# Will this change to a Trainium2 kernel pass its check?

The kernel runs 3 model parts in a row (gemma, jetmoe, whisper) on the 8 cores of one Trainium2 chip. It is written with Tile and Bass and kept as a source tree under src/, which a build step joins into one file. The check builds it, runs it in the instruction-level simulator with the race detector on, and compares the outputs with a reference. The source before the change passes.

## The change

~~~diff
--- a/src/schedule.py
+++ b/src/schedule.py
@@ -1,6 +1,6 @@
 from src.common.handover import in_place, to_everyone
 from src.common.order import Warm, look_back
-from src.gemma.config import NT
+from src.gemma.config import NG, NT
 from src.gemma.order_attention import attention_half
 from src.gemma.down import output_columns, store as store_gemma
 from src.gemma.plan import place_output
@@ -19,30 +19,30 @@
     background, before_x, cross_half, first_norm, first_residual, mlp_half as whisper_mlp, queries, self_attention,
 )
 from src.whisper.plan import open_exchange, place_first, place_late, place_middle, place_small, place_x
-def early_pieces(j, end, window=1):
+def early_pieces(j, end, parts=1):
     first = len(j.ring.slots)
     add_slots(j, end)
-    load_ring(j, first, end, window=window, parts=4)
+    load_ring(j, first, end, window=2, parts=parts)
 def gemma(g, j):
     attention_half(g)
     place_gates(j)
     load_gates(j)
     first_units(g)
     other_units(g, 1)
-    j.pieces = weight_pieces(j.ins)
-    place_ring(j)
-    early_pieces(j, 2)
     other_units(g, 2)
 def gemma_to_jetmoe(g, j):
     place_output(g)
     j.x = in_place(g.out_all, D_JETMOE)
+    j.pieces = weight_pieces(j.ins)
+    place_ring(j)
+    look_back(g.nc, [g.hid[NT - 1, NG - 1]])
     early_pieces(j, 3)
     down_tile(g, 0)
     first_part(j)
-    early_pieces(j, 5, window=8)
+    early_pieces(j, 5)
     down_tile(g, 1)
     second_part(j)
-    early_pieces(j, EARLY)
+    early_pieces(j, EARLY, parts=4)
     down_tile(g, 2)
     third_part(j)
     down_tile(g, 3, lambda: fourth_part(j))
~~~

## Review

The diff changes early_pieces, place_ring, weight_pieces and look_back in src/schedule.py. Where are these names, add_slots, load_ring and EARLY defined and called in src/?

~~~text
$ grep -rnE 'early_pieces|place_ring|weight_pieces|look_back|add_slots|load_ring|EARLY|\.hid\b' src
src/jetmoe/down.py:16:        k, SUMS.one(k.bank[b:], slot), w, k.hid[:, fb, :],
src/jetmoe/down.py:78:        (p.full[3], 1): [k.hid, *slots],
src/jetmoe/config.py:30:EARLY = 7
src/jetmoe/plan.py:31:def place_ring(k):
src/jetmoe/plan.py:33:def add_slots(k, end):
src/jetmoe/plan.py:61:    k.hid = k.map.tile("routed", "hid", [P, NF, CAP])
src/jetmoe/routed.py:64:        src, dst, sg = SUMS.of_bank(k.bank[b], fs.stop - fs.start), k.hid[:, fs, :], k.sg[:, fs, :]
src/jetmoe/routed.py:82:    done = {(p.started, 1): [k.hid, *k.bank, *slots], (p.upped, N_BANKS): [k.sg, k.hT]}
src/jetmoe/loads.py:17:def load_ring(k, first, end, **how):
src/jetmoe/loads.py:23:def weight_pieces(ins):
src/whisper/mlp.py:28:            out=k.hid[:, m, :], in_=k.pre[:, m, :], func=AF.Gelu_apprx_tanh, bias=k.upGB[:, m, 1:2], scale=1.0
src/whisper/mlp.py:59:        (summed, 3): [k.hid, k.w_down, *dn],
src/whisper/mlp.py:66:            dn[b][:, j - lo, :], lhsT=k.w_down[:, m, j::NK], rhs=k.hid[:, m, :], start=m == 0 and j == lo,
src/whisper/order.py:1:from src.common.order import Background, look_back
src/whisper/order.py:147:    look_back(k.nc, [k.x_landing, *k.w_qkv, *k.w_ck, *k.mem[:4], k.w_oO, k.w_oC, k.rowsB, k.rowsO, k.b_up])
src/whisper/plan.py:82:    k.hid = m.tile("late2", "hid", [P, NM, T])
src/schedule.py:2:from src.common.order import Warm, look_back
src/schedule.py:9:from src.jetmoe.config import D as D_JETMOE, EARLY, LAST, OWN, RING, TB, batch_columns
src/schedule.py:10:from src.jetmoe.loads import load_gates, load_ring, weight_pieces
src/schedule.py:15:from src.jetmoe.plan import add_slots, place_gates, place_last_bank, place_ring
src/schedule.py:22:def early_pieces(j, end, window=1):
src/schedule.py:24:    add_slots(j, end)
src/schedule.py:25:    load_ring(j, first, end, window=window, parts=4)
src/schedule.py:32:    j.pieces = weight_pieces(j.ins)
src/schedule.py:33:    place_ring(j)
src/schedule.py:34:    early_pieces(j, 2)
src/schedule.py:39:    early_pieces(j, 3)
src/schedule.py:42:    early_pieces(j, 5, window=8)
src/schedule.py:45:    early_pieces(j, EARLY)
src/schedule.py:69:    look_back(g.nc, [g.out_all[NT - 1]])
src/schedule.py:70:    add_slots(j, RING)
src/schedule.py:71:    load_ring(j, EARLY, RING)
src/schedule.py:78:    load_ring(j, RING, None)
src/gemma/order_mlp.py:9:    k.hid = {}
src/gemma/order_mlp.py:37:    k.ex_hid = k.net.open(k.hid.values(), sends=12, lanes=5)
src/gemma/down.py:11:    pairs = [(k.hid[t, g][:, r, j, :], k.w_down[9 * r + 3 * g + j]) for r, g, j in ORDER]
src/gemma/mlp.py:46:    k.ex_hid.everyone(k.hid[t, g][:], src[:], **slots(2)).wait()
src/gemma/plan.py:68:        k.hid.update({(t, g): k.map.tile(f"hid{t}", f"hid{t}{g}", [P, N_CORES, 3, P]) for g in range(NG)})
src/common/order.py:17:def look_back(nc, tiles):
~~~

The grep gave load_ring at src/jetmoe/loads.py:17, weight_pieces at 23, place_ring at src/jetmoe/plan.py:31, add_slots at 33, look_back at src/common/order.py:17 and EARLY = 7. What does load_ring do with window and parts, on which queues?

~~~text
$ cat -n src/jetmoe/loads.py | sed -n '1,60p'
1	import concourse.bass as bass
2	from src.common.stream import Load, by_partition, by_tile, whole
3	from src.common.types import P, POOL, ts
4	from src.jetmoe.config import DOWN, N_PIECES, OWN, PIECE, QOWN, TB
5	def load_gates(k):
6	    loads = [whole(k.gates, by_tile(k.ins["gates"])), whole(k.gT16, by_partition(k.ins["g_m"]))]
7	    k.stream.section("jetmoe_gates", loads)
8	def load_shared(k):
9	    slices = [(k.ws[:, n], by_partition(k.ins[name])) for n, name in enumerate(("w_sg", "w_su"))]
10	    loads = [Load([k.ws], slices), whole(k.wsd, by_partition(k.ins["w_sd"]))]
11	    k.stream.section("jetmoe_shared", loads, window=(0, 2))
12	def load_own_gates(k):
13	    first = k.index.on(k.nc.scalar) * QOWN
14	    k.stream.aside(
15	        k.nc.scalar, [(k.gates_own[b::TB, :], k.ins["gates"][bass.ds(first + P * b, QOWN), :]) for b in range(TB)]
16	    )
17	def load_ring(k, first, end, **how):
18	    k.stream.section(f"ring{first}", [k.ring.feed(first, k.pieces[first:end], **how)])
19	def keep_own_rows(k):
20	    for _, rank in k.net.topology.arms(POOL):
21	        for b in range(TB):
22	            k.nc.gpsimd.dma_start(out=k.sx[OWN + b : P : TB, :], in_=k.x[b][ts(rank, QOWN), :])
23	def weight_pieces(ins):
24	    pieces = []
25	    for name in ("w_gate", "w_up"):
26	        v = ins[name][:, :, :].rearrange("o (p j) f -> p (o j f)", p=P)
27	        pieces += [(v[:, ts(c, PIECE)], (PIECE,)) for c in range(N_PIECES)]
28	    v = ins["w_down"][:, :, :].rearrange("o (fb p) d -> p (o fb) d", p=P)
29	    pieces += [(v[:, r : r + nr, c * P : (c + nc) * P], (nr, nc * P)) for r, nr, c, nc in DOWN]
30	    return pieces
~~~

The same grep placed place_ring at src/jetmoe/plan.py:31 and add_slots at line 33. Which map regions hold the ring, and which tiles lie in them?

~~~text
$ cat -n src/jetmoe/plan.py | sed -n '1,70p'
1	from src.common.arena import Space
2	from src.common.ring import Ring
3	from src.common.types import F32, I32, N_CORES, P
4	from src.jetmoe.config import (
5	    BATCHES, CAP, D, DSL, E, FSJ, FSL, IN_SBUF, ND, NF, N_BANKS, OWN, PIECE, RING, T, TB, batch_width,
6	)
7	def place_gates(k):
8	    k.gates = k.map.tile("gates", "gates", [P, TB, E])
9	    k.gT16 = k.map.tile("gates", "gT16", [P, ND])
10	def place_early(k):
11	    m: Space = k.map
12	    k.ws = m.tile("shared", "ws", [P, 2, ND, FSL])
13	    k.wsd = m.tile("shared", "wsd", [P, FSJ, DSL])
14	    k.gates_own = m.tile("early", "gates_own", [OWN, E])
15	    k.lower = m.tile("early", "lower", [P, P])
16	    k.iota1 = m.tile("early", "iota1", [P, CAP], F32)
17	    k.before = m.tile("early", "before", [P, E + 1])
18	    k.pair = m.tile("early", "pair", [P, OWN])
19	    k.is_mine = m.tile("early", "is_mine", [P, E], F32)
20	    k.total = m.tile("early", "total", [P, E])
21	    k.gT = m.tile("early", "gT", [P, ND], F32)
22	    k.pos1 = m.tile("early", "pos1", [P, TB, E], F32)
23	    k.pick = m.tile("early", "pick", [P, TB, CAP])
24	    k.starts = m.tile("early", "starts", [1, E + 1], I32)
25	    k.weigh = m.tile("early", "weigh", [P, 2, OWN])
26	    k.groups = m.tile("early", "groups", [P, N_CORES + 1])
27	    k.limit = m.tile("early", "limit", [N_CORES + 1, 1], F32)
28	    k.flag = m.tile("early", "flag", [1, 1], I32)
29	    k.ssq = m.tile("early", "ssq", [P, TB], F32)
30	    k.rstd = m.tile("early", "rstd", [P, TB], F32)
31	def place_ring(k):
32	    k.ring = Ring(k.sems, RING)
33	def add_slots(k, end):
34	    for n in range(len(k.ring.slots), end):
35	        k.ring.slots.append(k.map.tile(f"slot{n}", f"slot{n}", [P, PIECE]))
36	def place_start(k):
37	    m = k.map
38	    k.xT = m.tile("xT", "xT", [P, ND, T])
39	    k.sx = m.tile("rows", "sx", [P, D])
40	    k.hT = m.tile("rows", "hT", [P, ND, CAP])
41	    k.hsT = m.tile("rows", "hsT", [P, 2, T])
42	    k.s_send = m.tile("rows", "s_send", [P, TB, DSL])
43	    k.slot_rstd = m.tile("rows", "slot_rstd", [P, CAP], F32)
44	    k.hs_last = m.tile("rows", "hs_last", [P, FSL])
45	    k.sg_last = m.tile("rows", "sg_last", [P, FSL], F32)
46	    k.bank = [None, *(m.bank("all", [P, 512], turn=i) for i in range(1, N_BANKS))]
47	def place_last_bank(k):
48	    k.bank[0] = k.map.bank("all", [P, 512])
49	def place_experts(k):
50	    m = k.map
51	    k.hs_all = m.tile("hs_all", "hs_all", [P, FSJ, T])
52	    k.y_recv = [m.tile("arrive", f"y_recv{i}", [P, 2, batch_width(i)]) for i in range(len(BATCHES))]
53	    k.near, k.far = [], []
54	    for i, in_sbuf in enumerate(IN_SBUF):
55	        n, rows = batch_width(i), T - in_sbuf * OWN
56	        k.near.append(m.tile("near", f"near{i}", [P, in_sbuf // 2, n]))
57	        k.far.append([k.nc.dram_tensor(f"far{i}", [rows, n], k.near[i].dtype)] if rows else [])
58	    k.sg = m.tile("sg", "sg", [P, NF, CAP], F32)
59	def place_routed(k):
60	    k.map.free("xT")
61	    k.hid = k.map.tile("routed", "hid", [P, NF, CAP])
62	    k.yw = k.map.tile("routed", "yw", [P, ND, 2, N_CORES, 16])
63	def place_send(k):
64	    k.map.free("shared")
65	    k.y_send = [k.map.tile("send", f"y_send{i}", [P, 2, batch_width(i)]) for i in range(len(BATCHES))]
66	def open_exchange(k, *hand_over):
67	    landing = [k.hs_all, k.sx[0:OWN, :], *k.y_recv, *k.near, *(far for fars in k.far for far in fars), *hand_over]
68	    k.ex = k.net.open(landing, sends=3 + 2 * len(BATCHES) + len(hand_over) * 2, lanes=7)
~~~

The listings of loads.py and plan.py showed that load_ring hands its keyword arguments on to k.ring.feed and that add_slots appends to k.ring.slots. The ring code is likely under src/common. What does look_back at src/common/order.py:17 do to the tiles it is given?

~~~text
$ cat -n src/common/order.py | sed -n '1,60p'
1	from concourse import mybir
2	from src.common.types import P
3	def run(steps, count=None):
4	    while count is None or count > 0:
5	        try:
6	            next(steps)
7	        except StopIteration:
8	            return
9	        if count is not None:
10	            count -= 1
11	def start_after(tc, what, earlier, reason="keep bulk loads out of the exchange's way"):
12	    data = mybir.DependencyInfo(mybir.DependencyClass.Sync, mybir.DependencyReason.DATA)
13	    tc.add_manual_dep(what, earlier.ins.name, data, reason=reason)
14	def ignore(tc, later, earlier, reason):
15	    for one in earlier:
16	        tc.declare_no_dep(later.ins, one.ins, reason=reason)
17	def look_back(nc, tiles):
18	    nc.sync.keepalive_nop([nc.sync.lower_ap(tile[:]) for tile in tiles])
19	WIDTH = 512
20	def make_zeros(k, region):
21	    zeros = k.map.tile(region, "zeros", [P, WIDTH])
22	    k.nc.vector.memset(zeros[:], 0.0)
23	    return zeros
24	class Warm:
25	    def __init__(self, k, zeros, place=None):
26	        self.k, self.zeros = k, zeros
27	        self.place = place or (lambda bank: k.map.bank(bank, [P, WIDTH]))
28	    def __call__(self, count, bank):
29	        out, zeros = self.place(bank), self.zeros
30	        for _ in range(count):
31	            self.k.nc.tensor.matmul(out[:], zeros[:, 0:P], zeros[:], start=True, stop=True)
32	class Background:
33	    def __init__(self, k, units, needs):
34	        self.k, self.units, self.needs = k, units, needs
35	        self.evacuate, self.pending = None, ""
36	        self.loads = []
37	    def run(self, names, load=True):
38	        for name in names.split():
39	            assert not self.pending or not self.needs(name, self.pending), (name, self.pending)
40	            after = self.units.pop(name)()
41	            self.settle()
42	            self.evacuate, self.pending = after, name
43	            if self.loads and load:
44	                self.k.stream.behind([self.loads.pop(0)], self.k.last)
45	    def settle(self):
46	        if self.evacuate:
47	            self.evacuate()
48	        self.evacuate, self.pending = None, ""
~~~

load_ring passes window and parts to k.ring.feed, Ring is imported from src/common/ring.py, and look_back is a keepalive_nop on nc.sync reading its tiles. What do feed and the ring's counts do with window=2, parts=1 and parts=4?

~~~text
$ cat -n src/common/ring.py | sed -n '1,70p'
1	from dataclasses import dataclass
2	@dataclass
3	class Feed:
4	    ring: "Ring"
5	    first: int
6	    sources: list
7	    window: int = None
8	    parts: int = 1
9	    def listed(self):
10	        return self.ring.holding(self.first, self.first + len(self.sources))
11	    def load(self, sync):
12	        ring = self.ring
13	        for i, (src, shape) in enumerate(self.sources, self.first):
14	            if i >= ring.count:
15	                sync.wait_ge(ring.freed, i - ring.count + 1)
16	            size = 1
17	            for extent in shape:
18	                size *= extent
19	            dst = ring.slots[i % ring.count][:, 0:size]
20	            if len(shape) == 2:
21	                dst = dst.rearrange("p (a d) -> p a d", a=shape[0])
22	            step = dst.shape[1] // self.parts
23	            for at in range(0, dst.shape[1], step):
24	                if self.window and len(ring.dues) >= self.window:
25	                    sync.wait_ge(*ring.dues[-self.window])
26	                sem = ring.due(i)
27	                sync.dma_start(out=dst[:, at : at + step], in_=src[:, at : at + step]).then_inc(sem, 16)
28	class Ring:
29	    def __init__(self, sems, count):
30	        self.count, self.slots = count, []
31	        self.fed = sems.many("fed", count)
32	        self.freed = sems.one("freed")
33	        self.counts = [0] * count
34	        self.dues = []
35	        self.complete = {}
36	    def holding(self, first, end):
37	        return [self.slots[i % self.count] for i in range(first, min(end, first + self.count))]
38	    def feed(self, first, sources, window=None, parts=1):
39	        return Feed(self, first, sources, window, parts)
40	    def due(self, i):
41	        n = i % self.count
42	        self.counts[n] += 16
43	        self.complete[i] = self.fed[n], self.counts[n]
44	        self.dues.append(self.complete[i])
45	        return self.fed[n]
46	    def take(self, engine, i):
47	        engine.wait_ge(*self.complete[i])
48	        return self.slots[i % self.count]
49	class Signals:
50	    def __init__(self):
51	        self.owed = []
52	    def __call__(self, instruction, *sems):
53	        queue = [*self.owed, *sems]
54	        if queue:
55	            instruction.then_inc(queue[0], 1)
56	        self.owed = queue[1:]
57	class Blocks:
58	    def __init__(self, ring, engine, first, count, per_piece):
59	        self.ring, self.engine, self.first, self.per_piece = ring, engine, first, per_piece
60	        self.left, self.pieces = [per_piece] * count, []
61	    def at(self, n, width):
62	        i, at = divmod(n, self.per_piece)
63	        while len(self.pieces) <= i:
64	            self.pieces.append(self.ring.take(self.engine, self.first + len(self.pieces)))
65	        return self.pieces[i][:, at * width : (at + 1) * width]
66	    def used(self, n):
67	        i = n // self.per_piece
68	        self.left[i] -= 1
69	        return [] if self.left[i] else [self.ring.freed]
~~~

Ring.feed's result goes to k.stream.section, and Load comes from src/common/stream.py. How does section choose queues, windows and semaphores for a load, and what does it wait for?

~~~text
$ cat -n src/common/stream.py | sed -n '1,80p'
1	from dataclasses import dataclass
2	from src.common.order import start_after
3	from src.common.steps import critical
4	from src.common.types import P
5	N_SEMS = 24
6	@dataclass
7	class Load:
8	    tiles: list
9	    pieces: list
10	def by_partition(ap):
11	    rest = " ".join("abc"[: len(ap.shape) - 1])
12	    return ap.rearrange(f"(p k) {rest} -> p k {rest}", p=P)
13	def by_tile(ap):
14	    rest = " ".join("abc"[: len(ap.shape) - 1])
15	    return ap.rearrange(f"(t p) {rest} -> p t {rest}", p=P)
16	def as_row(ap):
17	    return ap.rearrange("(o n) -> o n", o=1)
18	def in_steps(tile, src, step):
19	    return Load([tile], [(tile[:, i : i + step], src[:, i : i + step]) for i in range(0, tile.shape[1], step)])
20	def whole(tile, src):
21	    return Load([tile], [(tile[:], src)])
22	class Stream:
23	    def __init__(self, tc, sems):
24	        self.tc, self.nc, self.sems = tc, tc.nc, sems
25	        self.turns = sems.many("load", N_SEMS)
26	        self.began = sems.one("stream_began")
27	        self.turn = 0
28	    def _listed(self, load, counts, done):
29	        for dst, src in load.pieces:
30	            sem = self.turns[self.turn % N_SEMS]
31	            self.turn += 1
32	            counts[sem] = counts.get(sem, 0) + 16
33	            done.setdefault((sem, counts[sem]), []).extend(load.tiles)
34	            yield sem, counts[sem], dst, src
35	    def section(self, name, loads, after=None, window=None):
36	        counts, done, queue = {}, {}, []
37	        for load in loads:
38	            if isinstance(load, Load):
39	                queue.extend(self._listed(load, counts, done))
40	            else:
41	                done.setdefault((self.began, 1), []).extend(load.listed())
42	                queue.append(load)
43	        sync, landed = self.nc.sync, []
44	        with critical(self, name, done) as section:
45	            if after is not None:
46	                start_after(self.tc, section, after)
47	            if (self.began, 1) in done:
48	                sync.nop().then_inc(self.began, 1)
49	            for item in queue:
50	                if not isinstance(item, tuple):
51	                    item.load(sync)
52	                    continue
53	                sem, value, dst, src = item
54	                if window and len(landed) >= max(window):
55	                    sync.wait_ge(*landed[-window[1]])
56	                if len(landed) >= N_SEMS:
57	                    sync.wait_ge(*landed[-N_SEMS])
58	                sync.dma_start(out=dst, in_=src).then_inc(sem, 16)
59	                landed.append((sem, value))
60	    def behind(self, pieces, earlier):
61	        for n, (dst, src) in enumerate(pieces):
62	            load = self.nc.sync.dma_start(out=dst, in_=src)
63	            if n == 0:
64	                start_after(self.tc, load.ins, earlier)
65	    def aside(self, engine, pieces):
66	        for dst, src in pieces:
67	            engine.dma_start(out=dst, in_=src)
~~~

The first grep showed look_back, add_slots and load_ring also at src/schedule.py:69-78. What stands around gemma and gemma_to_jetmoe, and which regions does this file lay out for the slots?

~~~text
$ cat -n src/schedule.py | sed -n '20,99p'
20	)
21	from src.whisper.plan import open_exchange, place_first, place_late, place_middle, place_small, place_x
22	def early_pieces(j, end, window=1):
23	    first = len(j.ring.slots)
24	    add_slots(j, end)
25	    load_ring(j, first, end, window=window, parts=4)
26	def gemma(g, j):
27	    attention_half(g)
28	    place_gates(j)
29	    load_gates(j)
30	    first_units(g)
31	    other_units(g, 1)
32	    j.pieces = weight_pieces(j.ins)
33	    place_ring(j)
34	    early_pieces(j, 2)
35	    other_units(g, 2)
36	def gemma_to_jetmoe(g, j):
37	    place_output(g)
38	    j.x = in_place(g.out_all, D_JETMOE)
39	    early_pieces(j, 3)
40	    down_tile(g, 0)
41	    first_part(j)
42	    early_pieces(j, 5, window=8)
43	    down_tile(g, 1)
44	    second_part(j)
45	    early_pieces(j, EARLY)
46	    down_tile(g, 2)
47	    third_part(j)
48	    down_tile(g, 3, lambda: fourth_part(j))
49	    begin_start(j)
50	    turn_half(j, 0, 0)
51	    last_share(g)
52	    gather(j, 0)
53	    output_columns(g, 2)
54	    turn_half(j, 0, 1)
55	    gather(j, 1)
56	    turn_half(j, 1, 0)
57	    output_columns(g, 3)
58	    place_last_bank(j)
59	    turn_half(j, 1, 1)
60	    shared_tile(j, 0)
61	    gather(j, 2)
62	    turn_half(j, 2, 0)
63	    shared_tile(j, 1)
64	    turn_half(j, 2, 1)
65	    load_counts(j)
66	    end_gemma(g)
67	def jetmoe(g, j, w):
68	    store_gemma(g, range(NT - 1))
69	    look_back(g.nc, [g.out_all[NT - 1]])
70	    add_slots(j, RING)
71	    load_ring(j, EARLY, RING)
72	    store_gemma(g, [NT - 1])
73	    last_tiles(j)
74	    g.map.free("rows")
75	    j.map.free("hidden")
76	    fall_back(j)
77	    j.map.free("keep", "temp")
78	    load_ring(j, RING, None)
79	    place_x(w)
80	    projections(j, w.x_landing)
81	def jetmoe_to_whisper(j, w):
82	    def hand_on(k, i):
83	        cols = batch_columns(i)
84	        n = min(cols.stop, D_WHISPER) - cols.start
85	        if n > 0:
86	            to_everyone(k.ex, w.x_landing, slice(cols.start, cols.start + n), k.near[i][0:OWN:TB, 0, 0:n])
87	    rows(j)
88	    place_first(w)
89	    load_first(w)
90	    w.warm = Warm(w, j.warm.zeros)
91	    before_x(w)
92	    for i in range(LAST):
93	        sum_batch(j, i)
94	        hand_on(j, i)
95	    last_rows(j)
96	    place_middle(w)
97	    background(w)
98	def whisper(j, w):
99	    open_exchange(w)
~~~

With parts=4 and window=2, ring.py:25 at the third part of slot 5 waits for fed[5]>=16 while the second part's increment on fed[5] may be in flight; the old window=1 left one outstanding. Hazards: that partial wait, slots sharing bytes, and look_back stalling sync. Where does the library judge a semaphore wait with several DMA increments?

~~~text
$ grep -rnE '[Ss]emaphore.*race|race.*[Ss]emaphore|out.of.order|any order|in.flight|FIFO' docs
(library or docs, not printed)
~~~

Those lines of src/schedule.py name gemma's place_output but no region layout. For the byte hazard: where are the slot regions, hid regions and the output region laid out, and who frees or opens them?

~~~text
$ grep -rnE 'slot[0-9{]|hid[0-9{]|"hidden"|def place_output|out_all =|\.free\(|"gates"|fed\b|freed' src
src/jetmoe/down.py:40:            p.signal(mm, *(sems + [p.freed] * ((a, c) == order[-1])))
src/jetmoe/down.py:99:        k.nc.gpsimd.wait_ge(p.freed, SEND_BEHIND)
src/jetmoe/overflow.py:83:    m.free("dense_w")
src/jetmoe/overflow.py:85:    m.free("dense_w")
src/jetmoe/overflow.py:92:    m.free("dense_w", "dense_a", "dense_b")
src/jetmoe/shared.py:20:    sg = k.map.tile("hidden", f"sg{b}", [P, FSL], F32) if p is None else k.sg_last
src/jetmoe/shared.py:21:    hs = k.map.tile("hidden", f"hs{b}", [P, FSL], BF16) if p is None else k.hs_last
src/jetmoe/order.py:48:    k.map.free("route")
src/jetmoe/order.py:96:    k.map.free(*(f"slot{i}" for i in range(RING)), "sg", "hs_all")
src/jetmoe/order.py:101:    k.map.free("routed")
src/jetmoe/order.py:110:    k.map.free("rows", "early", "send", "arrive")
src/jetmoe/plan.py:8:    k.gates = k.map.tile("gates", "gates", [P, TB, E])
src/jetmoe/plan.py:9:    k.gT16 = k.map.tile("gates", "gT16", [P, ND])
src/jetmoe/plan.py:35:        k.ring.slots.append(k.map.tile(f"slot{n}", f"slot{n}", [P, PIECE]))
src/jetmoe/plan.py:60:    k.map.free("xT")
src/jetmoe/plan.py:64:    k.map.free("shared")
src/jetmoe/routed.py:15:        self.freed = k.ring.freed
src/jetmoe/routed.py:80:    freed_by_act = {(0, PER_BANK * b): lambda b=b: wait(p.gated, b + 1) for b in range(N_BANKS)}
src/jetmoe/routed.py:84:        Projection(k, p, 1).run([(j, f) for j in range(ND) for f in range(NF)], freed_by_act)
src/jetmoe/loads.py:6:    loads = [whole(k.gates, by_tile(k.ins["gates"])), whole(k.gT16, by_partition(k.ins["g_m"]))]
src/jetmoe/loads.py:15:        k.nc.scalar, [(k.gates_own[b::TB, :], k.ins["gates"][bass.ds(first + P * b, QOWN), :]) for b in range(TB)]
src/schedule.py:74:    g.map.free("rows")
src/schedule.py:75:    j.map.free("hidden")
src/schedule.py:77:    j.map.free("keep", "temp")
src/gemma/order_mlp.py:76:        k.map.free("work")
src/gemma/order_mlp.py:77:    k.map.free(f"hid{t}")
src/gemma/order_mlp.py:79:        k.map.free("wo", "w0", "w1_down")
src/gemma/order_mlp.py:84:    k.map.free("keep", "mine")
src/gemma/plan.py:8:    k.x = [m.tile("hid0", f"x{t}", [P, D]) for t in range(NT)]
src/gemma/plan.py:9:    k.wq = m.tile("hid2", "wq", [P, KD, HD])
src/gemma/plan.py:10:    k.wk = m.tile("hid2", "wk", [P, KD, P])
src/gemma/plan.py:11:    k.wv = m.tile("hid2", "wv", [P, KD, P])
src/gemma/plan.py:23:    k.xT = [m.tile("hid1", f"xT{u}", [P, KD, 256]) for u in range(2)]
src/gemma/plan.py:24:    k.mixT = [m.tile("hid3", f"mixT{t}", [P, N_CORES, 2, P]) for t in range(NT)]
src/gemma/plan.py:67:        k.map.free(f"hid{t}")
src/gemma/plan.py:68:        k.hid.update({(t, g): k.map.tile(f"hid{t}", f"hid{t}{g}", [P, N_CORES, 3, P]) for g in range(NG)})
src/gemma/plan.py:69:def place_output(k):
src/gemma/plan.py:71:    m.free("h2", "w2", "wr")
src/gemma/plan.py:74:    k.out_all = [m.tile("rows", f"out{t}", [P, N_CORES, COLS]) for t in range(NT)]
src/gemma/loads.py:41:    k.map.free(f"w{g}")
(65 lines in all)
~~~

The docs grep pointed to docs/trainium-docs/engines/05-dma-engines.md:131, on order within an issuing queue, and :152, on two DMAs in flight on one semaphore. The src grep gave some frees, but no slot layout in the lines printed. Does order on the sync queue rescue the wait of 16 on fed[5] with 32 possible?

~~~text
$ cat -n docs/trainium-docs/engines/05-dma-engines.md | sed -n '128,160p'
(library or docs, not printed)
~~~

The slot layout was not shown by the src grep, which only named the regions as slot0 on. For the byte hazard: which lines give the regions of the maps, the order of work, w2 and h2, and the ring's offsets?

~~~text
$ grep -rnE 'slot|"w2"|"h2"|Space\(|Arena\(|region\(' src
src/jetmoe/dispatch.py:37:def slot_scales_prepare(k):
src/jetmoe/dispatch.py:44:def slot_scales(k):
src/jetmoe/dispatch.py:47:    copy(k.nc, DVE, k.slot_rstd[:], out)
src/jetmoe/dispatch.py:51:            k.hT[:, j, :], gather_place(k, j), k.gT[:, j : j + 1], k.slot_rstd[:], ALU.mult, ALU.mult
src/jetmoe/dispatch.py:56:            ignore(k.tc, done, k.squares, "the slots' scales come from the squares already")
src/jetmoe/down.py:9:from src.jetmoe.routed import slots_matmul
src/jetmoe/down.py:14:    b, slot = down_place(blk)
src/jetmoe/down.py:15:    return slots_matmul(
src/jetmoe/down.py:16:        k, SUMS.one(k.bank[b:], slot), w, k.hid[:, fb, :],
src/jetmoe/down.py:17:        first=fb == 0, start=fb == 0 and slot == 0, stop=fb == NF - 1,
src/jetmoe/down.py:72:    slots = k.ring.holding(2 * N_PIECES, 2 * N_PIECES + len(DOWN))
src/jetmoe/down.py:78:        (p.full[3], 1): [k.hid, *slots],
src/jetmoe/route.py:39:def number_slots(k):
src/jetmoe/route.py:70:def load_slots_in_use(k):
src/jetmoe/route.py:71:    (k.n_slots,) = load_values(k, k.starts[0:1, E : E + 1], [PE], 16, CAP, CLAMPED)
src/jetmoe/order.py:8:    evacuate_gathered, evacuate_tile, gather_tile, norm_scale, slot_scales, slot_scales_prepare, sum_squares,
src/jetmoe/order.py:16:    count_routed, load_slots_in_use, load_window_starts, make_tables, number_slots, owner_totals, pick_mine,
src/jetmoe/order.py:32:    number_slots(k)
src/jetmoe/order.py:62:    load_slots_in_use(k)
src/jetmoe/order.py:71:    slot_scales_prepare(k)
src/jetmoe/order.py:73:    slot_scales(k)
src/jetmoe/order.py:96:    k.map.free(*(f"slot{i}" for i in range(RING)), "sg", "hs_all")
src/jetmoe/plan.py:33:def add_slots(k, end):
src/jetmoe/plan.py:34:    for n in range(len(k.ring.slots), end):
src/jetmoe/plan.py:35:        k.ring.slots.append(k.map.tile(f"slot{n}", f"slot{n}", [P, PIECE]))
src/jetmoe/plan.py:43:    k.slot_rstd = m.tile("rows", "slot_rstd", [P, CAP], F32)
src/jetmoe/routed.py:18:def slots_matmul(k, out, lhsT, rhs, first, **how):
src/jetmoe/routed.py:35:            b, slot = divmod(f, PER_BANK)
src/jetmoe/routed.py:36:            mm = slots_matmul(
src/jetmoe/routed.py:38:                first=j == 0, start=j == 0 and slot == 0, stop=j == ND - 1,
src/jetmoe/routed.py:41:            if j == ND - 1 and (slot == PER_BANK - 1 or f == NF - 1):
src/jetmoe/routed.py:69:    slots = k.ring.holding(0, N_PIECES)
src/jetmoe/routed.py:70:    used = [k.hsT, k.hs_last, k.sg_last, k.rstd, k.const.ident, k.sg, k.hT, k.gT, k.slot_rstd, *k.bank]
src/jetmoe/routed.py:71:    with critical(k, "gate", {(p.tile3, 4): used + slots}):
src/jetmoe/routed.py:73:        nc.tensor.move_shape([k.shape_reg], [[(1, k.n_slots)]])
src/jetmoe/routed.py:81:    slots = k.ring.holding(N_PIECES, 2 * N_PIECES)
src/jetmoe/routed.py:82:    done = {(p.started, 1): [k.hid, *k.bank, *slots], (p.upped, N_BANKS): [k.sg, k.hT]}
src/whisper/cross_attn.py:2:from src.common.exchange import slots
src/whisper/cross_attn.py:105:    k.ex.everyone(k.CO[:], k.cmixO[:], **slots(1)).wait()
src/whisper/cross_attn.py:106:    k.ex.everyone(k.CM[:], k.cmixC[:], **slots(1)).wait()
(106 lines in all)
~~~

05-dma-engines.md said engines finish apart, so a later DMA's increments can fill an earlier count; queue order does not rescue it. The src grep gave no slot bytes in the lines printed, so layout stays open, as does look_back. The earlier docs grep pointed to docs/SKILL.md:58: does the simulator's checker reject a wait for 16 with two DMAs in flight on one semaphore?

~~~text
$ cat -n docs/SKILL.md | sed -n '48,66p'
(library or docs, not printed)
~~~

Those lines of docs/SKILL.md did not show how the checker judges such a wait; that stays a likely reading of 05-dma-engines.md. The slot layout and look_back stay open too. The wait on fed[5] is worked out from ring.py and weighs most. Does the check stop on a semaphore race there?

## Verdict

1. The change issues slots 0 to 2, then 3 and 4, with window=2 and parts=1, and slots 5 and 6 with window=2 and parts=4 (EARLY = 7).
2. Semaphores before: with window=1, ring.py:25 waits for the last entry of dues before each part, so one part at a time is in flight. With window=8, slot 3 begins with 3*4=12 entries, and the 8 parts of slots 3 and 4 wait for entries 4 to 11, of slots 1 and 2. The window=1 waits before slot 2's parts already cover these up to entry 10, and entry 11 is the full 64 of slot 2; slot 5 then waits for the full 64 of slot 4.
3. Semaphores now: with parts=1 each slot has one DMA on its own semaphore, so the waits at 16 are exact. Slot 5's first and second parts wait for slots 3 and 4. Its third part waits for dues[-2], fed[5]>=16, while parts one and two, together 32, may both be in flight on fed[5]. The engines finish apart, so increments of part two can fill the 16. Its fourth part waits for 32 with 48 issued, and slot 6 does the same.
4. The docs page, lines 147-152, describes this case; sync queue order does not close it. The checker's rule was not read, but a semaphore race is likely its report.
5. Bytes: slots 0 and 1 are placed later, after place_output; offsets were not read, so this is open, weighed low.
6. Deadlock: look_back reads hid[NT-1, NG-1] on nc.sync; its producers' needs were not read, so this is open, weighed low.

Forecast: semaphore race.

## The check

~~~text
tile_stack_gemma_jetmoe_whisper_b.py: 50 modules, 3237 lines
E   concourse.bass_interp.WorkerRaceCondition: Worker process crashed during simulation: 5 (exit code 1)
E   Worker 5 raised bass_rust.SemaphoreRace: SP (I-3877) waits for semaphore $176 fed5 >= 16, which can be met by SP (I-3873) (incremented it to 16) and also by SP (I-3875) (incremented it to 32): on hardware the wait may pass after either.
1 failed
~~~

## Finding the cause

The check answered yes: SemaphoreRace on fed5 >= 16, met by I-3873 and by I-3875. The slot layout and look_back were not reached by this message and remain open. Does the check pass once the four-part load of slots 5 and 6 keeps one part in flight, while the whole-slot loads keep two?

The message names SP's wait for fed5 >= 16, which I-3873 meets by bringing the count to 16 and I-3875 by bringing it to 32. The change sets window=2 in early_pieces of src/schedule.py and calls early_pieces(j, EARLY, parts=4) for slots 5 and 6. In src/common/ring.py the four parts of slot 5 all add 16 to fed[5]. Line 25 waits before the third part for dues[-2], which is fed[5] >= 16, with parts one and two both issued and worth 32 together. With window=1 before the change, the wait named the last part issued, so its count was the whole of what had been issued. Whole-slot loads with window=2 name another slot's semaphore, whose single DMA gives exactly 16.

~~~diff
--- a/src/schedule.py
+++ b/src/schedule.py
@@ -22,7 +22,7 @@
 def early_pieces(j, end, parts=1):
     first = len(j.ring.slots)
     add_slots(j, end)
-    load_ring(j, first, end, window=2, parts=parts)
+    load_ring(j, first, end, window=2 if parts == 1 else 1, parts=parts)
 def gemma(g, j):
     attention_half(g)
     place_gates(j)
~~~

The check likely passes. Each wait in the four-part load then names the full count issued on its semaphore, and the whole-slot waits name one DMA each. The risks left open are the bytes of slots 0 and 1 and the order around look_back, which were not read.

~~~text
tile_stack_gemma_jetmoe_whisper_b.py: 50 modules, 3237 lines
Relative error of output 0 in the simulator: 7.878e-03
Relative error of output 1 in the simulator: 8.921e-03
Relative error of output 2 in the simulator: 1.002e-02
1 passed
~~~

## Why

The change makes early_pieces in src/schedule.py use window=2 and loads slots 5 and 6 with parts=4. In src/common/ring.py the four parts of a slot add 16 each to one semaphore. Before slot 5's third part, line 25 waits for fed5 >= 16 with two parts issued and neither yet waited for. The first run reports SemaphoreRace there: I-3873 brings fed5 to 16, I-3875 to 32. Using window=1 where parts is not 1, with nothing else changed, made the check pass.

In these versions, the early loads failed where a window wait named a count that a later part, already issued, could also meet, and held where each such wait named either all that was issued on its semaphore or a count waited for before that semaphore's next part was issued.

Read before the verdict: src/jetmoe/loads.py:1-60, src/jetmoe/plan.py:1-70, src/common/order.py:1-60, src/common/ring.py:1-70, src/common/stream.py:1-80, src/schedule.py:20-99, docs/trainium-docs/engines/05-dma-engines.md:128-160, docs/SKILL.md:48-66.
